# Will this change to a Trainium2 kernel pass its check?

The kernel runs 4 model parts in a row (deberta, fastc, griffin, zamba) on the 8 cores of one Trainium2 chip. It is written with Tile and Bass and kept as a source tree under src/, which a build step joins into one file. The check builds it, runs it in the instruction-level simulator with the race detector on, and compares the outputs with a reference. The source before the change passes.

## The change

~~~diff
--- /dev/null
+++ b/src/common/sems.py
@@ -0,0 +1,7 @@
+COUNTS = {"pe": 6, "act": 5, "dve": 7, "pool": 4}
+class Sems:
+    def __init__(self, nc, tc):
+        print("free sems", len(nc.free_semaphores))
+        for engine, count in COUNTS.items():
+            setattr(self, engine, [tc.alloc_semaphore(f"{engine}{i}") for i in range(count)])
+
--- a/src/deberta/attend.py
+++ b/src/deberta/attend.py
@@ -1,49 +1,122 @@
-import concourse.bass as bass
 from concourse import mybir
 from src.common.arena import BF16, F32, P, WORK
 from src.common.consts import HALF0
 from src.deberta.config import E, T
 ACT, ALU, AXIS = mybir.ActivationFunctionType, mybir.AluOpType, mybir.AxisListType
+TILES, GROUPS = 9, 3
 def run(g):
     nc, d, arena = g.nc, g.deberta, g.arena
     put = lambda name, shape, dtype=BF16: arena.place(WORK, "de_" + name, shape, dtype)
     d.p, d.diag = put("p", [P, 2, T]), put("diag", [P, 2, P])
     d.pt = put("pt", [P, 2, 6, 384])
-    d.stat = put("stat", [P, 9, 4], F32)
+    d.stat = put("stat", [P, TILES, 4], F32)
     d.mixt = put("mixt", [P, 776])
+    d.bv = put("bv", [P, 2], F32)
     nc.gpsimd.memset(d.mixt[:], 0.0)
-    for n in range(9):
-        head, i = (0, n) if n < 6 else (1, n - 6)
-        lanes = slice(head * E, head * E + E)
-        q = (d.qb if head else d.qt)[lanes, i * P : (i + 1) * P]
-        s = arena.pair(n % 2, 384)
-        far = d.far_b[:, 256 - P * i :] if head else d.far_a[:, 640 - P * i :]
-        for j in range(2):
-            nc.tensor.matmul(s[:, j, :], lhsT=q, rhs=d.kt[lanes, j * 384 : (j + 1) * 384], start=True, stop=False)
-            nc.tensor.matmul(s[:, j, :], lhsT=g.c.anti[:], rhs=far[:, j * 384 : (j + 1) * 384], start=False, stop=True)
-        top, total, inv = (d.stat[:, n, k : k + 1] for k in range(3))
-        nc.vector.tensor_reduce(top, s, AXIS.XY, ALU.max, negate=True)
-        p = d.p[:, n % 2, :]
-        nc.scalar.activation(p.rearrange("p (b n) -> p b n", b=2), s, ACT.Exp, bias=top, accum_out=total)
-        nc.vector.reciprocal(inv, total)
-        diag = d.diag[:, n % 2, :]
-        nc.vector.tensor_scalar(diag, g.c.eye[:], inv, None, ALU.mult)
-        turned = arena.pair(2, 384)
-        for r in range(6):
-            nc.tensor.matmul(turned[:, r // 3, (r % 3) * P : (r % 3 + 1) * P], lhsT=p[:, r * P : (r + 1) * P], rhs=diag, start=True, stop=True)
-        group, at = n // 3 % 2, n % 3
-        out = d.pt[:, group, :, at * P : (at + 1) * P]
-        nc.vector.tensor_copy(out[:, 0:3, :], turned[:, 0, :].rearrange("p (r t) -> p r t", r=3))
-        nc.scalar.copy(out[:, 3:6, :], turned[:, 1, :].rearrange("p (r t) -> p r t", r=3))
-        if at == 2:
-            mix = arena.bank(6 + n // 3 % 2)[lanes, 0:384]
-            for r in range(6):
-                nc.tensor.matmul(mix, lhsT=d.v[:, r, lanes], rhs=d.pt[:, group, r, :], start=r == 0, stop=r == 5)
-            bias = d.cols[lanes, 2:3]
-            if head == 0:
-                first = 4 + 384 * (n // 3)
-                nc.vector.tensor_scalar(d.mixt[lanes, first : first + 384], mix, bias, None, ALU.add)
-            else:
-                for h in range(2):
-                    nc.vector.tensor_scalar(d.mixt[lanes, 4 + 384 * h : 388 + 384 * h], mix, bias, g.c.table[lanes, HALF0 + h : HALF0 + h + 1], ALU.add, ALU.mult)
+    nc.vector.tensor_scalar(d.bv[:], g.c.table[:, HALF0 : HALF0 + 2], d.cols[:, 2:3], None, ALU.mult)
+    scored, turned, mixed = g.sem.pe[:3]
+    raised, moved, stored_a = g.sem.act[:3]
+    peaked, inverted, scaled, kept, stored_b = g.sem.dve[:5]
+    done = {
+        (scored, TILES): [d.qt[:], d.qb[:], d.kt[:], d.far_a[:], d.far_b[:], g.c.anti[:]],
+        (raised, TILES): [arena.pairs[0][:], arena.pairs[1][:]],
+        (moved, TILES): [arena.pairs[2][:]],
+        (kept, TILES): [arena.pairs[2][:]],
+        (scaled, TILES): [d.stat[:], g.c.eye[:]],
+        (turned, 2 * TILES): [d.p[:], d.diag[:]],
+        (mixed, GROUPS): [d.v[:], d.pt[:]],
+        (stored_a, 3): [d.mixt[:], arena.pairs[3][:], d.cols[:], d.bv[:], g.c.table[:]],
+        (stored_b, 1): [d.mixt[:], arena.pairs[3][:], d.bv[:], g.c.table[:]],
+        (peaked, TILES): [],
+        (inverted, TILES): [],
+    }
+    with g.tc.tile_critical(name="de_attend", done=done):
+        for s in range(TILES + 3):
+            if s < TILES:
+                score(g, s, scored, raised)
+                top(g, s, scored, peaked)
+                lift(g, s, peaked, turned, raised)
+            if 2 <= s < TILES + 2:
+                keep(g, s - 2, turned, mixed, kept, moved)
+            if 1 <= s < TILES + 1:
+                scale(g, s - 1, raised, turned, inverted, scaled)
+                turn(g, s - 1, scaled, kept, moved, turned)
+            if s >= 5 and s % 3 == 2 or s == TILES + 2:
+                mix(g, (s - 5) // 3 if s < TILES + 2 else GROUPS - 1, kept, moved, mixed, stored_a)
+                store(g, (s - 5) // 3 if s < TILES + 2 else GROUPS - 1, mixed, stored_a, stored_b)
+def lanes_of(n):
+    return slice(E, 2 * E) if n >= 6 else slice(0, E)
+def score(g, n, scored, raised):
+    pe, d, lanes = g.nc.tensor, g.deberta, lanes_of(n)
+    i = n % 6
+    q, far = ((d.qb, d.far_b[:, 256 - P * i :]) if n >= 6 else (d.qt, d.far_a[:, 640 - P * i :]))
+    s = g.arena.pair(n % 2, 384)
+    if n >= 2:
+        pe.wait_ge(raised, n - 1)
+    for j in range(2):
+        cols = slice(j * 384, j * 384 + 384)
+        pe.matmul(s[:, j, :], lhsT=g.c.anti[:], rhs=far[:, cols], start=True, stop=False)
+        last = pe.matmul(s[:, j, :], lhsT=q[lanes, i * P : (i + 1) * P], rhs=d.kt[lanes, cols], start=False, stop=True)
+    last.then_inc(scored, 1)
+def top(g, n, scored, peaked):
+    dve = g.nc.vector
+    dve.wait_ge(scored, n + 1)
+    dve.tensor_reduce(g.deberta.stat[:, n, 0:1], g.arena.pair(n % 2, 384), AXIS.XY, ALU.max, negate=True).then_inc(peaked, 1)
+def lift(g, n, peaked, turned, raised):
+    act, d = g.nc.scalar, g.deberta
+    act.wait_ge(peaked, n + 1)
+    if n >= 2:
+        act.wait_ge(turned, 2 * (n - 1))
+    p = d.p[:, n % 2, :].rearrange("p (b n) -> p b n", b=2)
+    act.activation(p, g.arena.pair(n % 2, 384), ACT.Exp, bias=d.stat[:, n, 0:1], accum_out=d.stat[:, n, 1:2]).then_inc(raised, 1)
+def scale(g, n, raised, turned, inverted, scaled):
+    dve, d = g.nc.vector, g.deberta
+    dve.wait_ge(raised, n + 1)
+    dve.reciprocal(d.stat[:, n, 2:3], d.stat[:, n, 1:2]).then_inc(inverted, 1)
+    dve.wait_ge(inverted, n + 1)
+    if n >= 2:
+        dve.wait_ge(turned, 2 * (n - 1))
+    dve.tensor_scalar(d.diag[:, n % 2, :], g.c.eye[:], d.stat[:, n, 2:3], None, ALU.mult).then_inc(scaled, 1)
+def turn(g, n, scaled, kept, moved, turned):
+    pe, d = g.nc.tensor, g.deberta
+    pe.wait_ge(scaled, n + 1)
+    for bank, blocks, free in ((4, range(0, 4), moved), (5, range(4, 6), kept)):
+        if n >= 1:
+            pe.wait_ge(free, n)
+        for r in blocks:
+            out = g.arena.bank(bank)[:, (r - blocks[0]) * P : (r - blocks[0] + 1) * P]
+            last = pe.matmul(out, lhsT=d.p[:, n % 2, r * P : (r + 1) * P], rhs=d.diag[:, n % 2, :], start=True, stop=True)
+        last.then_inc(turned, 1)
+def keep(g, n, turned, mixed, kept, moved):
+    d, group, at = g.deberta, n // 3, n % 3 * P
+    out = d.pt[:, group % 2, :, at : at + P]
+    cut = lambda bank, r: g.arena.bank(bank)[:, 0 : r * P].rearrange("p (r t) -> p r t", r=r)
+    for engine, copy, value, to, src, sem in ((g.nc.scalar, g.nc.scalar.copy, 2 * n + 1, out[:, 0:4, :], cut(4, 4), moved),
+                                              (g.nc.vector, g.nc.vector.tensor_copy, 2 * n + 2, out[:, 4:6, :], cut(5, 2), kept)):
+        engine.wait_ge(turned, value)
+        if group >= 2 and at == 0:
+            engine.wait_ge(mixed, group - 1)
+        copy(to, src).then_inc(sem, 1)
+def mix(g, m, kept, moved, mixed, stored_a):
+    pe, d, lanes = g.nc.tensor, g.deberta, lanes_of(3 * m)
+    pe.wait_ge(kept, 3 * m + 3)
+    pe.wait_ge(moved, 3 * m + 3)
+    if m == 2:
+        pe.wait_ge(stored_a, 1)
+    for r in range(6):
+        last = pe.matmul(g.arena.bank(6 + m % 2)[lanes, 0:384], lhsT=d.v[:, r, lanes], rhs=d.pt[:, m % 2, r, :], start=r == 0, stop=r == 5)
+    last.then_inc(mixed, 1)
+def store(g, m, mixed, stored_a, stored_b):
+    act, dve, d, lanes = g.nc.scalar, g.nc.vector, g.deberta, lanes_of(3 * m)
+    mixed_m = g.arena.bank(6 + m % 2)[lanes, 0:384]
+    act.wait_ge(mixed, m + 1)
+    if m < 2:
+        act.activation(d.mixt[lanes, 4 + 384 * m : 388 + 384 * m], mixed_m, ACT.Identity, bias=d.cols[lanes, 2:3]).then_inc(stored_a, 1)
+        return
+    half = lambda h: (d.mixt[lanes, 4 + 384 * h : 388 + 384 * h], g.c.table[lanes, HALF0 + h : HALF0 + h + 1], d.bv[lanes, h : h + 1])
+    out, mask, bias = half(0)
+    act.activation(out, mixed_m, ACT.Identity, scale=mask, bias=bias).then_inc(stored_a, 1)
+    out, mask, bias = half(1)
+    dve.wait_ge(mixed, m + 1)
+    dve.tensor_scalar(out, mixed_m, mask, bias, ALU.mult, ALU.add).then_inc(stored_b, 1)
 
--- a/src/main.py
+++ b/src/main.py
@@ -3,6 +3,7 @@
 from src.common.arena import Arena
 from src.common.consts import Consts
 from src.common.exchange import Exchange
+from src.common.sems import Sems
 from src.common.stream import Stream
 from src.deberta import config as deberta
 from src.griffin import config as griffin
@@ -19,6 +20,7 @@
     nc = tc.nc
     arena = Arena(nc)
     g = SimpleNamespace(nc=nc, tc=tc, ins=ins, outs=outs, arena=arena)
+    g.sem = Sems(nc, tc)
     g.c = Consts(nc, arena)
     g.stream = Stream(nc, arena)
     g.exchange = Exchange(nc, tc)
~~~

## Review

The change moves attend.py into a tile_critical block with hand-placed semaphores. Which files make up src/?

~~~text
$ wc -l src/*
    1 src/NAME
    1 src/__init__.py
  206 src/build.py
    1 src/common/__init__.py
   33 src/common/arena.py
   14 src/common/blocks.py
   32 src/common/consts.py
   24 src/common/exchange.py
   13 src/common/norms.py
   20 src/common/stream.py
    6 src/common/vectors.py
    1 src/deberta/__init__.py
   48 src/deberta/attend.py
    9 src/deberta/config.py
   35 src/deberta/ffn.py
   51 src/deberta/load.py
   32 src/deberta/mix.py
   39 src/deberta/project.py
    1 src/fastc/__init__.py
   38 src/fastc/attend.py
   15 src/fastc/close.py
   13 src/fastc/config.py
   45 src/fastc/conv.py
   26 src/fastc/half.py
   48 src/fastc/load.py
   43 src/fastc/project.py
    1 src/griffin/__init__.py
   15 src/griffin/config.py
   48 src/griffin/enter.py
   62 src/griffin/load.py
   34 src/griffin/mlp.py
   33 src/griffin/recur.py
   44 src/griffin/rows.py
   25 src/main.py
   33 src/schedule.py
    1 src/zamba/__init__.py
   40 src/zamba/close.py
   11 src/zamba/config.py
   55 src/zamba/enter.py
   68 src/zamba/load.py
   37 src/zamba/mix.py
 1302 total
~~~

The listing showed 1302 lines in all, with the arena, the exchange and the stream under src/common. Which lines of src/common set banks, pairs and WORK?

~~~text
$ grep -rnE . src/common/arena.py
1:from concourse import bass, mybir
2:BF16 = mybir.dt.bfloat16
3:F32 = mybir.dt.float32
4:SIZE = {BF16: 2, F32: 4}
5:P = 128
6:CONSTS = (16512, 16512 + 8192)
7:WEIGHTS = (CONSTS[1], CONSTS[1] + 9 * 12288)
8:WORK = (WEIGHTS[1], 229344)
9:class Arena:
10:    def __init__(self, nc):
11:        self.nc, self.at, self.first = nc, {}, {}
12:        self.slab = nc.alloc_sbuf_tensor("slab", [P, (WORK[1] - CONSTS[0]) // 4], F32)
13:        self.pairs = [nc.alloc_psum_tensor(f"pair{i}", [P, 1024], F32) for i in range(4)]
14:    def place(self, region, name, shape, dtype=BF16):
15:        at = self.at.setdefault(region, region[0])
16:        size = SIZE[dtype]
17:        for n in shape[1:]:
18:            size *= n
19:        self.at[region] = at + -(-size // 32) * 32
20:        self.first[name] = at
21:        assert self.at[region] <= region[1], f"{name}: region ends at {region[1]}, needs {self.at[region]}"
22:        return self.nc.alloc_sbuf_tensor_at(name, list(shape), dtype, offset=at)
23:    def over(self, old, name, shape, dtype=BF16):
24:        return self.nc.alloc_sbuf_tensor_at(name, list(shape), dtype, offset=self.first[old])
25:    def restart(self, region, at=None):
26:        self.at[region] = region[0] if at is None else at
27:    def bank(self, i, dtype=F32):
28:        ap = self.pairs[i // 2][:, (i % 2) * 512 : (i % 2 + 1) * 512]
29:        return ap if dtype == F32 else ap.bitcast(dtype)
30:    def pair(self, i, width):
31:        return self.pairs[i][:].rearrange("p (b n) -> p b n", b=2)[:, :, 0:width]
32:def recut(view, steps):
33:    return bass.AP(view.tensor, view.offset, steps)
~~~

Lines 10 to 30 of arena.py set the banks as halves of four PSUM pairs and place work tiles in sequence by offset. Which lines of src/ touch semaphores, critical sections, barriers, arena restarts or overlays, and in what phase order?

~~~text
$ grep -rnE 'sem|critical|barrier|restart|\.over\(|priority|\.run\(|attend|then_inc|wait_ge' src
src/main.py:25:    schedule.run(g)
src/griffin/mlp.py:15:    r.part, r.parts = arena.over("gr_keep", "gr_part", [128, KD, T]), r.put("parts", [128, 8, T])
src/schedule.py:2:from src.deberta import attend, ffn, load, mix, project
src/schedule.py:3:from src.fastc import attend as fc_attend, close as fc_close, conv as fc_conv, half as fc_half, load as fc_load, project as fc_project
src/schedule.py:7:    load.run(g)
src/schedule.py:8:    project.run(g)
src/schedule.py:9:    attend.run(g)
src/schedule.py:10:    mix.run(g)
src/schedule.py:11:    ffn.run(g)
src/schedule.py:12:    g.arena.restart(WORK)
src/schedule.py:13:    fc_load.run(g)
src/schedule.py:15:    fc_half.run(g, 1)
src/schedule.py:17:    fc_project.run(g)
src/schedule.py:18:    fc_attend.run(g)
src/schedule.py:19:    fc_conv.run(g)
src/schedule.py:20:    fc_half.run(g, 2)
src/schedule.py:21:    fc_close.run(g)
src/schedule.py:22:    g.arena.restart(WORK)
src/schedule.py:23:    gr_load.run(g)
src/schedule.py:24:    gr_enter.run(g)
src/schedule.py:25:    gr_recur.run(g)
src/schedule.py:26:    gr_rows.run(g)
src/schedule.py:28:    gr_mlp.run(g)
src/schedule.py:29:    g.arena.restart(WORK)
src/schedule.py:30:    za_load.run(g)
src/schedule.py:31:    za_enter.run(g)
src/schedule.py:32:    za_mix.run(g)
src/schedule.py:33:    za_close.run(g)
src/common/arena.py:25:    def restart(self, region, at=None):
src/common/exchange.py:10:        with self.tc.collective(replica_groups=GROUP, shared_outs=[out], sems=1) as cc:
src/common/exchange.py:11:            inc = cc.remote_dma_broadcast_einops(out, src, remote_sem=cc.sems[0], **pattern)
src/common/exchange.py:12:            cc.wait_inc(cc.sems[0], inc, acquire=[out])
~~~

Which lines of project.py in src/deberta write v and qb, and on which engine?

~~~text
$ cat -n src/deberta/project.py | sed -n '1,39p'
1	import concourse.bass as bass
2	from concourse import mybir
3	from src.common import vectors
4	from src.common.arena import BF16, P, WORK
5	from src.deberta.config import D, E, KC, T
6	ACT, ALU = mybir.ActivationFunctionType, mybir.AluOpType
7	def run(g):
8	    nc, d, arena = g.nc, g.deberta, g.arena
9	    put = lambda name, shape, dtype=BF16: arena.place(WORK, "de_" + name, shape, dtype)
10	    vectors.turn(g, d.rows, d.cols, 15, 7)
11	    odd = nc.vector.partition_id() % 2
12	    d.w = put("w_ab", [P, 3, KC, P])
13	    for n in range(3):
14	        w = d.w_qkv[:, n * 1152 : (n + 1) * 1152].rearrange("p (k m) -> p k m", k=KC)
15	        nc.vector.tensor_copy(d.w[:, n, :, 0:E], w[:, :, bass.ds(odd * P, E)])
16	        nc.vector.tensor_copy(d.w[:, n, :, E:P], w[:, :, E:P])
17	    d.xt = put("xt", [P, KC, T])
18	    for i in range(6):
19	        bank = arena.bank(i % 2, BF16)[:, 0:D].rearrange("p (k t) -> p k t", k=KC)
20	        for k in range(KC):
21	            nc.tensor.transpose(bank[:, k, :], d.x[:, i, :].rearrange("p (f k) -> p k f", k=KC)[:, k, :], g.c.eye[:])
22	        out = d.xt[:, :, i * P : (i + 1) * P]
23	        nc.vector.tensor_copy(out, bank) if i % 2 else nc.scalar.copy(out, bank)
24	    d.qt, d.kt, d.v = put("qt", [P, T]), put("kt", [P, T]), put("v", [P, 6, P])
25	    d.qb = put("qb", [P, 384])
26	    for j in range(2):
27	        half = slice(j * 384, j * 384 + 384)
28	        q, k_ = arena.bank(2 + j)[:, 0:384], arena.bank(4 + j)[:, 0:384]
29	        for n, out in ((0, q), (1, k_)):
30	            for k in range(KC):
31	                nc.tensor.matmul(out, lhsT=d.w[:, n, k, :], rhs=d.xt[:, k, half], start=k == 0, stop=k == KC - 1)
32	        nc.vector.tensor_scalar(d.qt[:, half], q, d.cols[:, 0:1], 0.125, ALU.add, ALU.mult)
33	        nc.scalar.activation(d.kt[:, half], k_, ACT.Identity, bias=d.cols[:, 1:2])
34	    for i in range(6):
35	        v = arena.bank(6 + i // 4)[:, (i % 4) * P : (i % 4 + 1) * P]
36	        for k in range(KC):
37	            nc.tensor.matmul(v, lhsT=d.xt[:, k, i * P : (i + 1) * P], rhs=d.w[:, 2, k, :], start=k == 0, stop=k == KC - 1)
38	        nc.vector.tensor_copy(d.v[:, i, :], v)
39	    nc.vector.tensor_copy(d.qb[E:P, :], d.qt[E:P, bass.ds(odd * 384, 384)])
~~~

The grep of src/ showed the phase order in schedule.py lines 7 to 33 and one collective in exchange.py with its own semaphore; project.py line 38 writes v and line 39 qb on the vector engine. Where in lib/ is tile_critical defined, with its done argument and semaphores?

~~~text
$ grep -rnE 'tile_critical|def alloc_semaphore|free_semaphores|class .*Critical|\bdone: ' lib/concourse
(library or docs, not printed)
~~~

The grep pointed to lib/concourse/tile_rust.pyi lines 734, 751 and 849 for alloc_semaphore, free_semaphores and tile_critical with its done map. What do the lines at tile_critical say about entry waits and the completeness of done?

~~~text
$ cat -n lib/concourse/tile_rust.pyi | sed -n '846,922p'
(library or docs, not printed)
~~~

Lines 849 to 855 of the stub show the signature of tile_critical, with a done map from semaphore and value to access patterns; they state neither entry waits nor completeness. Which lines of docs/ describe the section with done?

~~~text
$ grep -rnE 'done=|tile_critical|alloc_semaphore' docs
(library or docs, not printed)
~~~

The grep pointed to docs/trainium-docs/programming-models/02-tile.md lines 118 to 173, where the section with done shares ordering between Tile and the kernel. Which rule could refuse or race here?

~~~text
$ cat -n docs/trainium-docs/programming-models/02-tile.md | sed -n '116,180p'
(library or docs, not printed)
~~~

By item 2 on line 169 of 02-tile.md, ordering one body instruction against another is the kernel's part in a section with done=. Hazards to close: the pair, p, diag, pt and mixt overwrites, done totals, overlays with slab, row-tile matmuls, name joins. Where are slab, anti, eye, far, cols, table and mixt made or used?

~~~text
$ grep -rnE 'slab|\banti\b|\beye =|far_[ab]|\bcols =|\bcols,|self\.(table|eye|c)|HALF0|mixt|alloc_|PRELUDE|HEADER|banned|forbid|print' src
src/griffin/load.py:13:    r.rows, r.cols = put("rows", [64, P]), put("cols", [P, 64], F32)
src/griffin/load.py:21:    vectors.turn(g, r.rows, r.cols, 48, 7)
src/deberta/mix.py:10:    src = d.mixt[:, 0:ROWS]
src/deberta/project.py:10:    vectors.turn(g, d.rows, d.cols, 15, 7)
src/deberta/attend.py:4:from src.common.consts import HALF0
src/deberta/attend.py:13:    d.mixt = put("mixt", [P, 776])
src/deberta/attend.py:14:    nc.gpsimd.memset(d.mixt[:], 0.0)
src/deberta/attend.py:20:        far = d.far_b[:, 256 - P * i :] if head else d.far_a[:, 640 - P * i :]
src/deberta/attend.py:23:            nc.tensor.matmul(s[:, j, :], lhsT=g.c.anti[:], rhs=far[:, j * 384 : (j + 1) * 384], start=False, stop=True)
src/deberta/attend.py:45:                nc.vector.tensor_scalar(d.mixt[lanes, first : first + 384], mix, bias, None, ALU.add)
src/deberta/attend.py:48:                    nc.vector.tensor_scalar(d.mixt[lanes, 4 + 384 * h : 388 + 384 * h], mix, bias, g.c.table[lanes, HALF0 + h : HALF0 + h + 1], ALU.add, ALU.mult)
src/deberta/load.py:17:    d.rows, d.cols = put("rows", [16, P]), put("cols", [P, 16], F32)
src/deberta/load.py:24:    d.far_a, d.far_b = put("far_a", [P, 1408]), put("far_b", [P, 1024])
src/deberta/load.py:29:    hankel(d.far_a, odd * 2, 0)
src/deberta/load.py:30:    hankel(d.far_b, 1, 384 - 384 * odd)
src/common/arena.py:12:        self.slab = nc.alloc_sbuf_tensor("slab", [P, (WORK[1] - CONSTS[0]) // 4], F32)
src/common/arena.py:13:        self.pairs = [nc.alloc_psum_tensor(f"pair{i}", [P, 1024], F32) for i in range(4)]
src/common/arena.py:22:        return self.nc.alloc_sbuf_tensor_at(name, list(shape), dtype, offset=at)
src/common/arena.py:24:        return self.nc.alloc_sbuf_tensor_at(name, list(shape), dtype, offset=self.first[old])
src/common/consts.py:5:HALF0, HALF1, EDGE = 0, 1, 2
src/common/consts.py:10:        t[c, HALF0 + c % 2] = 1.0
src/common/consts.py:18:        eye, anti = nc.inline_tensor(flip, name="eye_c"), nc.inline_tensor(flip[::-1].copy(), name="anti_c")
src/common/consts.py:19:        self.eye32, raw = put("eye32", [P, P], F32), put("anti32", [P, P], F32)
src/common/consts.py:20:        self.eye, self.anti = put("eye", [P, P]), put("anti", [P, P])
src/common/consts.py:21:        nc.scalar.dma_start(out=self.eye32[:], in_=eye[:, :])
src/common/consts.py:22:        nc.scalar.dma_start(out=raw[:], in_=anti[:, :])
src/common/consts.py:23:        nc.vector.tensor_copy(self.eye[:], self.eye32[:])
src/common/consts.py:24:        nc.vector.tensor_copy(self.anti[:], raw[:])
src/common/consts.py:29:        self.table = put("table", [P, TABLE], F32)
src/common/consts.py:32:        nc.sync.dma_start(out=self.table[:], in_=core[bass.ds(self.pid, 1), :].partition_broadcast(P))
src/common/vectors.py:2:def turn(g, rows, cols, count, bank):
src/build.py:202:    print(f"{target.name}: {len(order)} modules, {len(out)} lines")
src/fastc/attend.py:10:    f.mixt = f.put("mixt", [128, KC, ROWS])
src/fastc/attend.py:32:        nc.vector.tensor_copy(f.mixt[lanes, m, :], mix)
src/fastc/attend.py:36:        nc.tensor.matmul(y, lhsT=f.mixt[:, m, :], rhs=f.w_mid[:, at : at + D], start=m == 0, stop=False)
src/fastc/load.py:12:    f.rows, f.cols = put("rows", [P, P]), put("cols", [P, P], F32)
src/fastc/load.py:28:    vectors.turn(g, f.rows, f.cols, NCOLS, 7)
src/zamba/load.py:15:    z.rows, z.cols = put("rows", [64, P]), put("cols", [P, 64], F32)
src/zamba/load.py:24:    vectors.turn(g, z.rows, z.cols, TAP + TAPS * BLOCKS, 7)
src/zamba/load.py:63:    nc, cols, n = g.nc, g.zamba.cols, out.shape[2]
~~~

The grep showed that eye, anti, table, far, cols and mixt are whole placed tensors, that the slab is named at arena.py line 12 alone, and that mix.py line 10 reads mixt. How does build.py rename module functions, given that attend.py now defines scale while also passing a keyword scale?

~~~text
$ grep -rnE 'def |re\.|ast\.|tokenize|raise|rename|global|keyword|assert' src/build.py
6:module's names by string (globals(), getattr on a module), assignments to another module's names.
15:FUNCS = (ast.FunctionDef, ast.AsyncFunctionDef, ast.Lambda)
16:COMPS = (ast.ListComp, ast.SetComp, ast.DictComp, ast.GeneratorExp)
19:def path_of(module):
23:def bound(nodes):
28:        if isinstance(n, (ast.FunctionDef, ast.AsyncFunctionDef, ast.ClassDef)):
30:        elif isinstance(n, (ast.Import, ast.ImportFrom)):
33:            todo += [x for x in ast.walk(n) if isinstance(x, ast.NamedExpr)]
34:        elif not isinstance(n, ast.Lambda):
35:            if isinstance(n, ast.Name) and not isinstance(n.ctx, ast.Load):
37:            if isinstance(n, (ast.ExceptHandler, ast.MatchAs, ast.MatchStar)) and n.name:
39:            todo += ast.iter_child_nodes(n)
44:    def __init__(self, name):
46:        self.tree = ast.parse(self.text, str(path_of(name)))
49:        for n in ast.walk(self.tree):
50:            ours = isinstance(n, ast.ImportFrom) and (n.level or (n.module or "").split(".")[0] == "src")
51:            ours = ours or isinstance(n, ast.Import) and any(a.name.split(".")[0] == "src" for a in n.names)
57:                    if isinstance(n, ast.Import):
65:            elif isinstance(n, ast.ImportFrom) and n.module == "__future__":
70:    def resolve(self, name, at):
78:    def edit(self, line, col, old, new):
82:    def visit(self, n, scopes, top):
86:        if isinstance(n, ast.Attribute) and isinstance(n.value, ast.Name) and n.value.id in self.modules and not local(n.value.id):
87:            assert isinstance(n.ctx, ast.Load) and n.lineno == n.end_lineno, f"{at}: not supported"
92:        if isinstance(n, ast.Name):
98:        if isinstance(n, (ast.Import, ast.ImportFrom)):
107:        if isinstance(n, ast.Global):
108:            self.edits.append((n.lineno, n.col_offset, n.end_col_offset, "global " + ", ".join(self.prefix + x for x in n.names)))
110:        if isinstance(n, (ast.FunctionDef, ast.AsyncFunctionDef, ast.ClassDef)) and not local(n.name) and n.name in self.own:
112:            self.edit(n.lineno, line.index(n.name.encode(), line.index(b"class " if isinstance(n, ast.ClassDef) else b"def ", n.col_offset) + 4), n.name, self.prefix + n.name)
122:            mine -= {g for x in ast.walk(n) if isinstance(x, ast.Global) for g in x.names}
126:        elif isinstance(n, ast.ClassDef):
127:            for x in (*n.bases, *n.keywords, *n.decorator_list):
133:            mine = {x.id for g in n.generators for x in ast.walk(g.target) if isinstance(x, ast.Name)}
135:            for x in ast.iter_child_nodes(n):
142:            for x in ast.iter_child_nodes(n):
145:    def joined(self):
158:def load(name):
168:def main():
175:    def needs(a, b, seen):  # whether loading a needs b loaded first
(42 lines in all)
~~~

Build.py lines 92 to 112 edit syntax-tree names and definitions by scope, so the keyword scale is not a name that they touch; the function scale is. In docs/, which rules decide alternating full and half-row matmuls into one PSUM bank, and the number of free semaphores?

~~~text
$ grep -rnE '[Rr]ow tiles?\b|row group|free semaphores|semaphores (per|in all|left)|256 semaphores|out of semaphores|runs? out of sem' docs
(library or docs, not printed)
~~~

The grep showed 256 semaphores per core, not the number free; and a separate-bank rule for concurrent row tiles. It pointed to docs/trainium-docs/memories/02-psum.md lines 187 to 189 on bank collisions. In the changed store, ACT and DVE both read bank 6 for m = 2 without mutual order: is that an offence, and does the check report it?

~~~text
$ cat -n docs/trainium-docs/memories/02-psum.md | sed -n '180,222p'
(library or docs, not printed)
~~~

By line 206 of 02-psum.md, the simulator's race detector reports a conflict, whatever the bytes, when accesses from two engines meet in the same bank and 32-partition quadrant without an order; line 189 counts a ScalarE read beside a VectorE read among the measured collisions. In store, m = 2 has two such reads. Open: slab overlap, free semaphores, work capacity. Does the check report the bank conflict?

## Verdict

1. The change moves the attention into a tile_critical section with done; 02-tile.md line 118 says Tile adds no waits between the instructions of the body. Before, attend.py line 48 ran both half stores on nc.vector.
2. Score pairs: score waits raised n-1; the lift that increments it waited for peaked. Closed.
3. p and diag: lift and scale wait turned 2(n-1); turn adds two per tile. Closed.
4. Banks 4 and 5: turn waits moved or kept n; keep waits 2n+1 or 2n+2. Closed.
5. pt: keep of tile 6 waits mixed 1 on both engines; mix waits kept and moved 3m+3. Closed.
6. Totals: turned 18, mixed 3, stored_a 3 (m = 0, 1, 2), stored_b 1, the others 9, equal to done. Closed.
7. Build names: build.py lines 92 to 112 edit names by scope. Likely closed.
8. Open, weighed low: the slab's overlap with listed tensors, the number of free semaphores, the room in WORK.
9. Heaviest: in store for m = 2, act.activation and dve.tensor_scalar both read bank 6, lanes E to 2E. store gives each engine a wait_ge for mixed 3, and gives the vector engine none on stored_a. By 02-psum.md lines 187 and 206, unordered accesses by two engines to one bank and quadrant conflict, reads included, and the detector reports them. This should fire as a data race.

Forecast: data race.

## The check

~~~text
tile_stack_deberta_fastc_griffin_zamba.py: 34 modules, 1206 lines
E   concourse.bass_interp.WorkerRaceCondition: Worker process crashed during simulation: 1 (exit code 1), 2 (exit code 1), 3 (exit code 1), 4 (exit code 1), 5 (exit code 1), 6 (exit code 1), 7 (exit code 1), 8 (exit code 1)
E   Worker 1 raised bass_rust.PsumBankConflict: PSUM bank conflict (core 0): DVE READ(pair3) and the earlier Activation READ(pair3) both use PSUM bank 6, partitions 64-95, and nothing orders them: the earlier instruction is Activation instruction #28 and engine DVE is only synchronized with Activation instructions through #27. Two engines may not access one 2048-byte PSUM bank within the same 32-partition quadrant at the same time, reads included and whether or not their bytes overlap (here partitions 64-127 on Activation and 64-127 on DVE): the bank is one single-ported RAM per partition and the hardware does not arbitrate. On trn2 the NEFF runs to completion and NRT reports TRAINIUM_NC_ERROR_TYPE_PSUM_COLLISION (NRT_EXEC_COMPLETED_WITH_ERR, code 1004), a colliding read can return corrupted data and a colliding Activation or DVE write is mostly dropped; measured for every pairing of a PE write, an Activation read or write and a DVE read or write in one block, clean across quadrants and across banks. Order the two with a semaphore wait, or put them on different banks. (neuron-cc's sc
E   Prior Instruction I-594 : ACT Activation wait:S[DMAHW1_88]>=16 out=[dt.bfloat16@timed_kernel/de_mixt_312_set+49668:[[776, 64], [1, 384]]] in=[dt.float32@pair3_set+65536:[[1024, 64], [1, 384]], dt.float32@timed_kernel/de_bv_313_set+128:[[2, 64], [1, 1]], dt.float32@timed_kernel/table_106_set+8192:[[128, 64], [1, 1]], 0] func=ActivationFunctionType.Identity  update:S[act2]++1 layer=timed_kernel
E   Current Instruction I-596 : DVE TensorScalarPtr wait:S[Pool_88]>=4 out=[dt.bfloat16@timed_kernel/de_mixt_312_set+50052:[[776, 64], [1, 384]]] in=[dt.float32@pair3_set+65536:[[1024, 64], [1, 384]], dt.float32@timed_kernel/table_106_set+8193:[[128, 64], [1, 1]], dt.float32@timed_kernel/de_bv_313_set+129:[[2, 64], [1, 1]]] op0=AluOpType.mult reverse0=False op1=AluOpType.add reverse1=False apply_transpose=False is_tensor_scalar_addr=False is_scalar_tensor_tensor=False is_tensor_tensor_scan=False negate_second_output=False  update:S[dve4]++1 layer=timed_kernel
E   Prior READ AP: PhysicalAccessPattern(ap=[[1024, 64], [1, 384]], offset=65536, dtype=dt.float32, dynamic_ap_info=None, memref='pair3', memsetref='pair3_set', shape_register=None, bass_ap=None)
E   Current READ AP: PhysicalAccessPattern(ap=[[1024, 64], [1, 384]], offset=65536, dtype=dt.float32, dynamic_ap_info=None, memref='pair3', memsetref='pair3_set', shape_register=None, bass_ap=None)
E   Prior Instruction Traceback:
E     File "test_sim_stack_deberta_fastc_griffin_zamba.py", line 1161, in test_tile_stack_deberta_fastc_griffin_zamba
E       _rtest()
E     File "test_sim_stack_deberta_fastc_griffin_zamba.py", line 867, in test_tile_stack_deberta_fastc_griffin_zamba
E       _ret = tile_stack_deberta_fastc_griffin_zamba_kernel(tc, ins, outs)
E     File "src/main.py:27, in tile_stack_deberta_fastc_griffin_zamba_kernel
E       schedule__run(g)
E     File "src/schedule.py:9, in schedule__run
E       deberta_attend__run(g)
E     File "src/deberta/attend.py:46, in deberta_attend__run
E       deberta_attend__store(g, (s - 5) // 3 if s < deberta_attend__TILES + 2 else deberta_attend__GROUPS - 1, mixed, stored_a, stored_b)
E     File "src/deberta/attend.py:118, in deberta_attend__store
E       act.activation(out, mixed_m, deberta_attend__ACT.Identity, scale=mask, bias=bias).then_inc(stored_a, 1)
E   Current Instruction Traceback:
E     File "test_sim_stack_deberta_fastc_griffin_zamba.py", line 1161, in test_tile_stack_deberta_fastc_griffin_zamba
E       _rtest()
E     File "test_sim_stack_deberta_fastc_griffin_zamba.py", line 867, in test_tile_stack_deberta_fastc_griffin_zamba
E       _ret = tile_stack_deberta_fastc_griffin_zamba_kernel(tc, ins, outs)
E     File "src/main.py:27, in tile_stack_deberta_fastc_griffin_zamba_kernel
E       schedule__run(g)
E     File "src/schedule.py:9, in schedule__run
E       deberta_attend__run(g)
E     File "src/deberta/attend.py:46, in deberta_attend__run
E       deberta_attend__store(g, (s - 5) // 3 if s < deberta_attend__TILES + 2 else deberta_attend__GROUPS - 1, mixed, stored_a, stored_b)
E     File "src/deberta/attend.py:121, in deberta_attend__store
E       dve.tensor_scalar(out, mixed_m, mask, bias, deberta_attend__ALU.mult, deberta_attend__ALU.add).then_inc(stored_b, 1)
E   (The other workers' errors are in this exception's `raised`, and on stderr.)
1 failed
~~~

## Finding the cause

The check did report the bank conflict: DVE instruction I-596 and Activation instruction I-594 read bank 6 of pair3 with nothing ordering them, at attend.py lines 121 and 118. Which lines of src/ increment or wait on stored_a, stored_b and mixed, and what count can the vector engine wait for?

~~~text
$ grep -rnE 'stored_a|stored_b|\bmixed\b' src
src/deberta/attend.py:17:    scored, turned, mixed = g.sem.pe[:3]
src/deberta/attend.py:18:    raised, moved, stored_a = g.sem.act[:3]
src/deberta/attend.py:19:    peaked, inverted, scaled, kept, stored_b = g.sem.dve[:5]
src/deberta/attend.py:27:        (mixed, GROUPS): [d.v[:], d.pt[:]],
src/deberta/attend.py:28:        (stored_a, 3): [d.mixt[:], arena.pairs[3][:], d.cols[:], d.bv[:], g.c.table[:]],
src/deberta/attend.py:29:        (stored_b, 1): [d.mixt[:], arena.pairs[3][:], d.bv[:], g.c.table[:]],
src/deberta/attend.py:40:                keep(g, s - 2, turned, mixed, kept, moved)
src/deberta/attend.py:45:                mix(g, (s - 5) // 3 if s < TILES + 2 else GROUPS - 1, kept, moved, mixed, stored_a)
src/deberta/attend.py:46:                store(g, (s - 5) // 3 if s < TILES + 2 else GROUPS - 1, mixed, stored_a, stored_b)
src/deberta/attend.py:90:def keep(g, n, turned, mixed, kept, moved):
src/deberta/attend.py:98:            engine.wait_ge(mixed, group - 1)
src/deberta/attend.py:100:def mix(g, m, kept, moved, mixed, stored_a):
src/deberta/attend.py:105:        pe.wait_ge(stored_a, 1)
src/deberta/attend.py:108:    last.then_inc(mixed, 1)
src/deberta/attend.py:109:def store(g, m, mixed, stored_a, stored_b):
src/deberta/attend.py:112:    act.wait_ge(mixed, m + 1)
src/deberta/attend.py:114:        act.activation(d.mixt[lanes, 4 + 384 * m : 388 + 384 * m], mixed_m, ACT.Identity, bias=d.cols[lanes, 2:3]).then_inc(stored_a, 1)
src/deberta/attend.py:118:    act.activation(out, mixed_m, ACT.Identity, scale=mask, bias=bias).then_inc(stored_a, 1)
src/deberta/attend.py:120:    dve.wait_ge(mixed, m + 1)
src/deberta/attend.py:121:    dve.tensor_scalar(out, mixed_m, mask, bias, ALU.mult, ALU.add).then_inc(stored_b, 1)
~~~

The grep showed two increment sites of stored_a, attend.py lines 114 and 118, both on the scalar engine, and the vector engine's wait on mixed at line 120. Does a wait on stored_a at m + 1 there order the two reads of bank 6?

The message names PSUM bank 6 of pair3: the Activation read at attend.py line 118 and the DVE read at line 121 are unordered and cover the same partitions, 64 to 127. For m = 2, line 112 makes the scalar engine wait for mixed 3 and line 120 makes the vector engine wait for the same value, and neither waits for the other. The section is raw Bass, so Tile orders nothing between them. The old code ran both halves on nc.vector; the change moved half 0 to the scalar engine in store and set this off. stored_a reaches 3 when that activation completes, after lines 114 (m = 0, 1) and 118 (m = 2) have each counted, so waiting for m + 1 = 3 orders the reads and also implies mixed 3.

~~~diff
--- a/src/deberta/attend.py
+++ b/src/deberta/attend.py
@@ -117,6 +117,6 @@
     out, mask, bias = half(0)
     act.activation(out, mixed_m, ACT.Identity, scale=mask, bias=bias).then_inc(stored_a, 1)
     out, mask, bias = half(1)
-    dve.wait_ge(mixed, m + 1)
+    dve.wait_ge(stored_a, m + 1)
     dve.tensor_scalar(out, mixed_m, mask, bias, ALU.mult, ALU.add).then_inc(stored_b, 1)
 
~~~

The bank conflict should disappear, because the vector engine's last store starts after the scalar engine's read of bank 6. No cycle is expected, since the scalar engine waits only for mixed at that point. The check will likely pass; a fault after this point was hidden by the stopped run and cannot be excluded.

~~~text
tile_stack_deberta_fastc_griffin_zamba.py: 34 modules, 1206 lines
Relative error of output 0 in the simulator: 3.128e-03
Relative error of output 1 in the simulator: 4.639e-03
Relative error of output 2 in the simulator: 7.485e-03
Relative error of output 3 in the simulator: 8.690e-03
1 passed
~~~

## Why

In src/deberta/attend.py, store splits the last group (m = 2) between two engines: act.activation at line 118 and dve.tensor_scalar at line 121 both read PSUM bank 6 of pair3 on partitions 64 to 127. Lines 112 and 120 made each engine wait for mixed at 3, and neither waited for the other. Worker 1 raised PsumBankConflict for these two reads. With line 120 changed to wait for stored_a at m + 1, the count that line 118 completes, the check passed; that line was the one edit between the two runs.

In these runs, the scalar and vector engines' reads of bank 6 on the same partitions failed with nothing ordering them and held with a semaphore wait between them, while the source before the change, which passes, made both reads on nc.vector.

Read before the verdict: src/deberta/project.py:1-39, lib/concourse/tile_rust.pyi:846-922, docs/trainium-docs/programming-models/02-tile.md:116-180, docs/trainium-docs/memories/02-psum.md:180-222.
